# Will this change to a Trainium2 kernel pass its check?

The kernel runs 3 model parts in a row (internvit, dcn, santa) on the 8 cores of one Trainium2 chip. It is written with Tile and Bass and kept as a source tree under src/, which a build step joins into one file. The check builds it, runs it in the instruction-level simulator with the race detector on, and compares the outputs with a reference. The source before the change passes.

## The change

~~~diff
--- a/src/common/exchange.py
+++ b/src/common/exchange.py
@@ -8,13 +8,16 @@
         self.sem, self.broadcasts, self.single, self.sources = sem, 0, Counter(), []
 class Line:
     def __init__(self, tc, cc):
-        self.tc, self.cc, self.used = tc, cc, 0
+        self.tc, self.cc, self.used, self.groups = tc, cc, 0, 0
         self.keep_count()
-    def _sem(self):
+    def _sem(self, own=False):
+        if own:
+            self.groups += 1
+            return self.cc.sems[-self.groups]
         self.used += 1
-        return self.cc.sems[self.used - 1]
+        return self.cc.sems[(self.used - 1) % (len(self.cc.sems) - 2)]
     def keep_count(self):
-        before, self.sent = getattr(self, "sent", None), Group(self._sem())
+        before, self.sent = getattr(self, "sent", None), Group(self._sem(own=True))
         return before
     def settle(self, group=None):
         g = group or self.sent
--- a/src/common/stream.py
+++ b/src/common/stream.py
@@ -1,7 +1,8 @@
 class Stream:
     def __init__(self, tc, arena):
         self.arena = arena
-        self.sems = [tc.alloc_semaphore(f"slot_{i}") for i in range(len(arena.ring))]
+        sems = [tc.alloc_semaphore(f"slot_{i}") for i in range(11)]
+        self.sems = sems + sems[:3] + sems[:5]
         self.keys, self.loads, self.slots, self.marks = [], {}, {}, {}
         self.next = 0
     def plan(self, loads, slots):
--- a/src/santa/mlp.py
+++ b/src/santa/mlp.py
@@ -10,13 +10,11 @@
         for p in (b, c):
             p.within(f)
         ready = statistics(k, f, s, pp[2][:, 1, 256:512], d.st3all)
-        b.product()
         c.turn()
-        b.evacuate()
         norm = Norm(k, f, s, spread(k, f, s, pp[2], *ready), pp[2])
         banks = [pp[i // 2][:, i % 2, :].rearrange("p (m q) -> p m q", m=2) for i in range(4)]
-        f.finish(f.pe.tick(warm(k, pp[0][:, 0, :], 20)), k.c.ones)
-        between = {2: [b.turn], 3: [c.statistics, b.statistics], 5: [c.keep, b.keep]}
+        f.finish(f.pe.tick(warm(k, pp[0][:, 0, :], 12)), k.c.ones)
+        between = {2: [b.product], 3: [b.evacuate, c.statistics], 5: [c.keep, b.turn], 6: [b.statistics], 7: [b.keep]}
         between[10] = [lambda: b.total(b.kept), lambda: c.total(c.kept), b.hidden, c.hidden]
         hid, done = up(k, f, s, norm, banks, between)
         blocks = s.yall[:].rearrange("p r m t -> p (r m) t")
--- a/src/schedule.py
+++ b/src/schedule.py
@@ -10,7 +10,7 @@
 from src.santa import mlp as smlp
 from src.santa.down import reduce
 from src.setup import arrivals, setup
-SEMS = 29
+SEMS = 16
 def run(k):
     v, m, d, s = setup(k)
     pp, tiles = k.arena.pp, arrivals(v, m, d, s)
@@ -82,15 +82,13 @@
     def piece(i):
         n = slice(0, 64 if i else P)
         line.swap((s.got[i][n], s.parts[i][n], "R p s t -> s p R t"))
-    smlp.run_down(k, s, 0)
-    piece(0)
+    for i in range(3):
+        smlp.run_down(k, s, i)
+        piece(i)
     finish.run_others(k, d, s)
     for p in (c, b):
         line.to_first(rows(s, p))
         store(k, s, "1" + p.name)
-    for i in (1, 2):
-        smlp.run_down(k, s, i)
-        piece(i)
     smlp.token_rows(k, s)
     store(k, s, "1A")
     for i in range(3):
--- a/src/setup.py
+++ b/src/setup.py
@@ -10,7 +10,7 @@
 SLOTS = [*range(19), 0, 11, 9]
 def setup(k):
     ins, slots = k.ins, k.stream.sems
-    k.sems = SimpleNamespace(x=slots[10:14], own=[slots[14], slots[4]], w=slots[15:18], early=slots[18], late=slots[9], tail=slots[2], rows=slots[3])
+    k.sems = SimpleNamespace(x=slots[0:4], own=[slots[4], slots[5]], w=slots[5:8], early=slots[8], late=slots[9], tail=slots[5], rows=slots[6])
     k.stream.plan(vit.loads(ins) + dcn.loads(ins) + santa.loads(ins), SLOTS)
     place, over = k.arena.place, k.arena.over_slots
     v, m, d, s = place("vit", vplan.ENTER), place("mlp", vplan.MLP), place("dcn", dplan.PLACES), place("santa", splan.PLACES)
~~~

## Review

The diff cuts the semaphore pool in src/schedule.py from 29 to 16, moves two run_down pieces ahead of finish.run_others, and folds stream semaphores. The question for these lines: how does run(k) order its stages, where is SEMS used, and where do the Line groups and swaps stand?

~~~text
$ cat -n src/schedule.py | sed -n '1,80p'
1	import concourse.bass as bass
2	from src.common import consts
3	from src.common.types import P
4	from src.dcn import cross0, cross1, finish, weights
5	from src.internvit import enter, half_b, ln1, qkv
6	from src.internvit import mlp as vmlp
7	from src.internvit.attend import Attend
8	from src.outputs import store
9	from src.santa import config as santa
10	from src.santa import mlp as smlp
11	from src.santa.down import reduce
12	from src.setup import arrivals, setup
13	SEMS = 29
14	def run(k):
15	    v, m, d, s = setup(k)
16	    pp, tiles = k.arena.pp, arrivals(v, m, d, s)
17	    att = Attend(k, v, (pp[0], pp[3]), [pp[2][:, i, :] for i in range(2)], [pp[1][:, i, :] for i in range(2)])
18	    ln1.padding(k, v)
19	    consts.make(k)
20	    with k.x.line(SEMS, [t[:] for t in tiles]) as line:
21	        internvit(k, line, v, m, d, s, att)
22	        dcn(k, line, m, d, s)
23	        tokens(k, line, m, d, s)
24	def internvit(k, line, v, m, d, s, att):
25	    ln1.statistics(k, v, lambda f, *ready: qkv.prepare(k, f, v, *ready))
26	    line.gather((v.srall[0 : ln1.ROWS], v.sr[0 : ln1.ROWS], "R p c -> S p R c"))
27	    ln1.own_rows(k, v)
28	    enter.run(k, v, att)
29	    enter.to_owners(line, v.mixa, v.gotA)
30	    line.settle()
31	    half_b.run(k, v, m, att)
32	    line.to_sibling(m.hA1[:], m.hA[:])
33	    enter.to_owners(line, v.mixb, v.gotB)
34	    line.settle()
35	    vmlp.first(k, v, m, lambda f: weights.fold(k, f), lambda f: small_loads(k, f, d, s))
36	    vmlp.second_own(k, m)
37	    line.to_sibling(m.hB[:, 1], m.hB[:, 0])
38	    line.settle()
39	    line.to_sibling(m.gA[:], m.sA[:])
40	    vmlp.second_up(k, m)
41	    vmlp.total_a(k, m)
42	    line.gather((d.yT, m.y0A, "R p j q -> S p R j q"))
43	def dcn(k, line, m, d, s):
44	    gather = lambda out, mine: line.gather((out, mine, "R p c -> S p R c"))
45	    swap = lambda p: line.swap((getattr(d, "d2got" + p), getattr(d, "d2p" + p), "R p s c -> s p R c"))
46	    cross0.run(k, d, m)
47	    gather(d.x1allA, d.x1hA), swap("A")
48	    line.settle()
49	    cross1.run_a(k, d, m)
50	    gather(d.stTallA[0:12], d.stTA[0:12]), gather(d.h2allA, d.h2A), gather(d.x1allBC, d.x1hBC)
51	    finish.run_a(k, d, s)
52	    gather(d.st3all[0:12], d.st3T[0:12])
53	    line.gather((s.yall, d.y1T, "R p m t -> S p R m t"))
54	    tokens_sent = line.keep_count()
55	    swap("BC")
56	    others = cross1.others(k, d, m, s)
57	    line.to_sibling(m.gB[:], m.sB[:])
58	    line.settle(tokens_sent)
59	    with k.flows.section("santa_load") as f:
60	        k.stream.behind_sends(f, "sd3")
61	    vmlp.total_b(k, m)
62	    line.to_first(own_rows(s, m, "A"))
63	    smlp.run_up(k, d, s, *others)
64	    gather(d.hsallBC, d.hsBC)
65	def small_loads(k, f, d, s):
66	    b_down = k.ins[santa.N + "b_down"]
67	    weights.load_columns(k, f, d)
68	    own = [(s.bd[:, at : at + n], b_down[bass.ds(k.spid * n + first, n)]) for at, n, first in ((0, 128, 0), (128, 64, 1024), (192, 64, 1536))]
69	    f.finish(weights.load_rows(k, f, d, *own), s.bd)
70	def rows(s, p):
71	    every = s.every1[p.name]
72	    return lambda r: every[0 : p.rows, r], p.y1[0 : p.rows], every
73	def own_rows(s, m, half):
74	    every = s.every0[half]
75	    return lambda r: every[:, r], getattr(m, "y0r" + half)[:], every
76	def tokens(k, line, m, d, s):
77	    a, b, c = d.parts
78	    smlp.own_rows(k, s, m)
79	    line.to_first(own_rows(s, m, "B"))
80	    for what in ("0A", "0B"):
~~~

It showed the stage order: run opens line with SEMS at line 20, and keep_count is called at line 54 with settle at line 58. The lines of tokens past 80 were not shown. The diff's largest change is in the Line class; the question is how settle, the broadcasts and _sem use each semaphore.

~~~text
$ cat -n src/common/exchange.py | sed -n '1,80p'
1	from collections import Counter
2	from contextlib import contextmanager
3	from concourse import mybir
4	from concourse.replica_groups import get_cc_xor_peer_info, get_hbm_peer
5	from src.common.types import CORES, GROUPS
6	class Group:
7	    def __init__(self, sem):
8	        self.sem, self.broadcasts, self.single, self.sources = sem, 0, Counter(), []
9	class Line:
10	    def __init__(self, tc, cc):
11	        self.tc, self.cc, self.used = tc, cc, 0
12	        self.keep_count()
13	    def _sem(self):
14	        self.used += 1
15	        return self.cc.sems[self.used - 1]
16	    def keep_count(self):
17	        before, self.sent = getattr(self, "sent", None), Group(self._sem())
18	        return before
19	    def settle(self, group=None):
20	        g = group or self.sent
21	        if g.single:
22	            for arm in self.tc.SwitchCoreId([mybir.EngineType.Pool], n=128):
23	                self.cc.wait_inc(g.sem, g.broadcasts + g.single[arm.logical], acquire_for_writing=g.sources, block_collective=True)
24	        else:
25	            self.cc.wait_inc(g.sem, g.broadcasts, acquire_for_writing=g.sources, block_collective=True)
26	        g.broadcasts, g.single, g.sources = 0, Counter(), []
27	    def _broadcast(self, items, kind):
28	        sem, g, total = self._sem(), self.sent, 0
29	        for out, mine, pattern in items:
30	            g.broadcasts += self.tc.nc.gpsimd.remote_dma_broadcast_local_sem_inc
31	            g.sources.append(mine[:])
32	            total += self.cc.remote_dma_broadcast_einops(out[:], mine[:], remote_sem=sem, local_sem=g.sem, **{kind: pattern})
33	        self.cc.wait_inc(sem, total, acquire=[out[:] for out, _, _ in items])
34	    def _single(self, arm, to, out, mine, sem):
35	        g = self.sent
36	        g.single[arm] += bin(to["dma_engine_mask"]).count("1")
37	        self.cc.remote_dma(out, mine, remote_sem=sem, local_sem=g.sem, **to)
38	    def gather(self, *items):
39	        self._broadcast(items, "repeat")
40	    def swap(self, *items):
41	        self._broadcast(items, "rearrange")
42	    def to_sibling(self, out, mine):
43	        sem = self._sem()
44	        self.sent.sources.append(mine)
45	        for arm in self.tc.SwitchCoreId([mybir.EngineType.Pool], n=128):
46	            peer = get_hbm_peer(arm.pa)
47	            to = dict(pid=peer.peer_pid, routing_id=peer.peer_routing_id, dma_engine_mask=peer.peer_dma_mask)
48	            self._single(arm.logical, to, out, mine, sem)
49	        self.cc.wait_inc(sem, 16, acquire=[out])
50	    def to_first(self, *items):
51	        sem = self._sem()
52	        self.sent.sources += [mine for _, mine, _ in items]
53	        route = lambda core, rank, node: get_cc_xor_peer_info(core, rank, node_id_4=node)
54	        total = sum(bin(route(r, r, 0).peer_dma_mask).count("1") for r in range(1, CORES))
55	        for arm in self.tc.SwitchCoreId([mybir.EngineType.Pool], n=128):
56	            rank = arm.logical % CORES
57	            if rank:
58	                peer = route(arm.logical, rank, arm.node_id_4)
59	                to = dict(pid=peer.peer_pid, routing_id=peer.peer_routing_id, dma_engine_mask=peer.peer_dma_mask)
60	                for slot, mine, _ in items:
61	                    self._single(arm.logical, to, slot(rank), mine, sem)
62	            else:
63	                self.cc.wait_inc(sem, total * len(items), acquire=[every[:] for _, _, every in items])
64	class Exchange:
65	    def __init__(self, k):
66	        self.k = k
67	    @contextmanager
68	    def line(self, n, outs):
69	        with self.k.tc.collective(replica_groups=GROUPS, sems=n, shared_outs=outs) as cc:
70	            yield Line(self.k.tc, cc)
~~~

The order of run is known from src/schedule.py lines 14 to 80. The diff also folds the slot semaphores of Stream in src/common/stream.py; the question is which slot semaphore each load increments and which count a reader waits for.

~~~text
$ cat -n src/common/stream.py | sed -n '1,70p'
1	class Stream:
2	    def __init__(self, tc, arena):
3	        self.arena = arena
4	        self.sems = [tc.alloc_semaphore(f"slot_{i}") for i in range(len(arena.ring))]
5	        self.keys, self.loads, self.slots, self.marks = [], {}, {}, {}
6	        self.next = 0
7	    def plan(self, loads, slots):
8	        for (key, parts), slot in zip(loads, slots, strict=True):
9	            self.keys.append(key)
10	            self.loads[key], self.slots[key] = parts, slot
11	    def slot(self, key):
12	        return self.arena.ring[self.slots[key]]
13	    def view(self, key, part=0):
14	        at = 0
15	        for i, (_, (a, b)) in enumerate(self.loads[key]):
16	            if i == part:
17	                return self.slot(key)[:, at : at + a * b].rearrange("p (a b) -> p a b", a=a)
18	            at += a * b
19	    def issue(self, flow, upto, credit=None):
20	        flow.sp.wait(credit)
21	        last = self.keys.index(upto)
22	        while self.next <= last:
23	            key = self.keys[self.next]
24	            for part, (src, (a, b)) in enumerate(self.loads[key]):
25	                out, sem = self.view(key, part), self.sems[self.slots[key]]
26	                n = a if key[0] == "s" else 1
27	                for i in range(n):
28	                    rows = slice(a // n * i, a // n * i + a // n)
29	                    self.marks[key] = flow.load(flow.sp, sem, out[:, rows, :], src[:, rows, :], **({"max_dma_last_dim": 1024} if n > 1 else {}))
30	            flow.finish(self.marks[key], self.slot(key))
31	            self.next += 1
32	    def behind_sends(self, flow, upto):
33	        m = flow.pool.tick(flow.pool.eng.memset(self.beat[:], 0.0))
34	        flow.finish(m, self.beat)
35	        self.issue(flow, upto, m)
36	    def ready(self, lane, key):
37	        lane.wait(self.marks[key])
~~~

Line takes one semaphore per gather, swap, to_sibling and to_first, and each Stream slot takes the semaphore at its ring index. Two hazards: remote semaphores repeated after 14 uses, and slot semaphores shared by several loads. The question is what order the lines of src/schedule.py past 80 give the uses of the remote semaphores.

~~~text
$ cat -n src/schedule.py | sed -n '76,125p'
76	def tokens(k, line, m, d, s):
77	    a, b, c = d.parts
78	    smlp.own_rows(k, s, m)
79	    line.to_first(own_rows(s, m, "B"))
80	    for what in ("0A", "0B"):
81	        store(k, s, what)
82	    def piece(i):
83	        n = slice(0, 64 if i else P)
84	        line.swap((s.got[i][n], s.parts[i][n], "R p s t -> s p R t"))
85	    smlp.run_down(k, s, 0)
86	    piece(0)
87	    finish.run_others(k, d, s)
88	    for p in (c, b):
89	        line.to_first(rows(s, p))
90	        store(k, s, "1" + p.name)
91	    for i in (1, 2):
92	        smlp.run_down(k, s, i)
93	        piece(i)
94	    smlp.token_rows(k, s)
95	    store(k, s, "1A")
96	    for i in range(3):
97	        reduce(k, s, i)
98	        y2 = ((s.every2a[i], P, s.y2a[i]), (s.every2b[i], 64, s.y2b[i]))
99	        line.to_first(*((lambda r, e=every, n=n: e[0:n, r], y[0:n], every) for every, n, y in y2))
100	        store(k, s, f"2.{i}")
101	    line.settle()
~~~

Lines 76 to 101 show the pieces, to_first calls and three reduces of tokens, with a settle last; what orders the loads that share a slot semaphore is not shown there. Stream.issue sends loads through flow.load and marks them. The question is whether src/common/flow.py lets two loads on one semaphore be in flight together.

~~~text
$ cat -n src/common/flow.py | sed -n '1,75p'
1	from contextlib import contextmanager
2	ENGINES = ("pe", "act", "dve", "pool", "sp")
3	SETS = 3
4	class Lane:
5	    def __init__(self, eng, sem, section):
6	        self.eng, self.sem, self.section, self.n, self.seen = eng, sem, section, 0, {}
7	    def tick(self, ins):
8	        ins.then_inc(self.sem, 1)
9	        self.n += 1
10	        return (self.sem, self.n, self.section)
11	    def wait(self, *marks):
12	        for mark in marks:
13	            if mark is not None and mark[2] == self.section and self.seen.get(id(mark[0]), 0) < mark[1]:
14	                self.seen[id(mark[0])] = mark[1]
15	                self.eng.wait_ge(mark[0], mark[1])
16	class Flow:
17	    def __init__(self, done, lanes, section):
18	        self.done, self.lanes, self.section, self.loads = done, lanes, section, {}
19	        for name, lane in lanes.items():
20	            setattr(self, name, lane)
21	    def load(self, lane, sem, out, in_, **how):
22	        lane.eng.dma_start(out=out, in_=in_, **how).then_inc(sem, 16)
23	        self.loads[sem] = self.loads.get(sem, 0) + 16
24	        return (sem, self.loads[sem], self.section)
25	    def finish(self, mark, *tensors):
26	        self.done.setdefault(mark[:2], []).extend(t[:] for t in tensors)
27	    def end(self, *tensors, lanes=ENGINES):
28	        for name in lanes:
29	            if self.lanes[name].n:
30	                self.finish((self.lanes[name].sem, self.lanes[name].n), *tensors)
31	class Flows:
32	    def __init__(self, tc):
33	        nc = tc.nc
34	        self.tc, self.count = tc, 0
35	        self.engines = dict(pe=nc.tensor, act=nc.scalar, dve=nc.vector, pool=nc.gpsimd, sp=nc.sync)
36	        shared = dict(pool=tc.alloc_semaphore("pool"), sp=None)
37	        self.sems = [shared | {e: tc.alloc_semaphore(f"{e}{i}") for e in ENGINES[:3]} for i in range(SETS)]
38	    @contextmanager
39	    def section(self, name):
40	        sems = self.sems[self.count % SETS]
41	        self.count += 1
42	        done = {}
43	        flow = Flow(done, {e: Lane(self.engines[e], sems[e], self.count) for e in ENGINES}, self.count)
44	        with self.tc.tile_critical(name=name, done=done):
45	            yield flow
46	            for lane in flow.lanes.values():
47	                if lane.n:
48	                    done.setdefault((lane.sem, lane.n), [])
49	            for sem, n in flow.loads.items():
50	                done.setdefault((sem, n), [])
~~~

Lines 21 to 24 of src/common/flow.py show that nothing there keeps two loads apart: each adds 16 to the count of its semaphore inside one section. The slot hazard turns on which loads one section issues. The question is where issue, behind_sends, ready and k.sems occur in src.

~~~text
$ grep -rnE '\.issue\(|behind_sends|\.ready\(|k\.sems|def loads|stream\.sems|keep_count|beat' src
src/internvit/config.py:12:def loads(ins):
src/internvit/mlp.py:9:        k.stream.behind_sends(f, "su3")
src/internvit/half_b.py:19:        k.stream.behind_sends(f, "d23")
src/internvit/plan.py:39:    "beat": ([1], F32, 76128),
src/internvit/enter.py:9:        k.stream.issue(f, "c0")
src/internvit/ln1.py:12:        v.loaded.append(f.load(f.sp, k.sems.x[i], v.xs[i][:], x[256 * i : 256 * i + 256, :].rearrange("(p t) c -> p t c", t=2)))
src/internvit/ln1.py:16:    xl = f.load(f.act, k.sems.own[0], v.xl[:], x[bass.ds(k.apid * P, P), :])
src/internvit/ln1.py:20:        f.load(f.act, k.sems.early, v.gb[:, i, :], ins[cfg.N + n].rearrange("(p j) -> p j", p=P))
src/internvit/ln1.py:22:        e = f.load(f.act, k.sems.early, v.brow[0:1, b, :], ins[cfg.N + "b_" + n].rearrange("(o c) -> o c", o=1))
src/internvit/ln1.py:25:    weights = [f.load(f.sp, k.sems.w[b], v.wraw[:, b], ins[cfg.N + "w_" + n].rearrange("(p j) c -> p j c", p=P)) for b, n in enumerate("qkv")]
src/internvit/ln1.py:30:    f.finish(k.late.load(f, f.sp, k.sems.late), v.pk1)
src/internvit/ln1.py:36:        k.stream.issue(f, "up0")
src/internvit/ln1.py:40:            own = f.load(f.sp, k.sems.own[1], v.xo[at : at + n, :], rows[bass.ds(k.spid * n, n), :])
src/schedule.py:54:    tokens_sent = line.keep_count()
src/schedule.py:60:        k.stream.behind_sends(f, "sd3")
src/dcn/config.py:4:def loads(ins):
src/dcn/weights.py:7:        k.stream.ready(f.dve, key)
src/dcn/weights.py:11:    f.finish(k.tail.load(f, f.sp, k.sems.tail), d.pk2)
src/dcn/weights.py:15:        mark = f.load(f.sp, k.sems.rows, t, row.partition_broadcast(P))
src/dcn/cross1.py:58:        k.stream.behind_sends(f, "sd0")
src/common/stream.py:32:    def behind_sends(self, flow, upto):
src/common/stream.py:33:        m = flow.pool.tick(flow.pool.eng.memset(self.beat[:], 0.0))
src/common/stream.py:34:        flow.finish(m, self.beat)
src/common/stream.py:35:        self.issue(flow, upto, m)
src/common/exchange.py:12:        self.keep_count()
src/common/exchange.py:16:    def keep_count(self):
src/setup.py:12:    ins, slots = k.ins, k.stream.sems
src/setup.py:13:    k.sems = SimpleNamespace(x=slots[10:14], own=[slots[14], slots[4]], w=slots[15:18], early=slots[18], late=slots[9], tail=slots[2], rows=slots[3])
src/setup.py:27:    k.stream.beat = v.beat
src/santa/config.py:5:def loads(ins):
~~~

The issue points are ln1.py:36 (up0), enter.py:9 (c0), half_b.py:19 (d23), internvit/mlp.py:9 (su3), cross1.py:58 (sd0) and schedule.py:60 (sd3), with k.sems loads in ln1 and weights. The question is which loads, in which order, src/internvit/config.py lists, which fixes the slot of each load.

~~~text
$ grep -rnE '^.*$' src/internvit/config.py
1:N = "internvit_"
2:D, HID = 1024, 2048
3:KB = D // 128
4:POS = 1024
5:HALVES = 2
6:HALF = POS // HALVES
7:HEADS, HEAD = 2, 64
8:OWN = 64
9:EPS = 1e-6
10:SCALE = HEAD**-0.5
11:LATE = [N + n for n in ("ls_a", "b_o", "g_m", "b_m", "b_up", "b_down", "ls_m")]
12:def loads(ins):
13:    rows = lambda n: ins[N + n].rearrange("(k p) c -> p k c", p=128)
14:    out = [(f"wo{j}", [(rows("w_o")[:, 4 * j : 4 * j + 4, :], (4, D))]) for j in range(2)]
15:    out += [(f"up{j}", [(rows("w_up")[:, 4 * (j % 2) : 4 * (j % 2) + 4, D * (j // 2) : D * (j // 2) + D], (4, D))]) for j in range(4)]
16:    out += [(f"down{j}", [(rows("w_down")[:, 4 * j : 4 * j + 4, :], (4, D))]) for j in range(4)]
17:    return out
~~~

The order of the dcn and santa loads, together with SLOTS, fixes their slots, as it does for the internvit list. The question is which keys src/santa/config.py lists, and in how many parts each of them is loaded.

~~~text
$ grep -rnE '\(\(|return|for |load|key|\[\(|range|^[A-Z]' src/santa/config.py
1:N = "santa_"
2:EPS = 1e-5
3:T = 192
4:COLUMNS = [N + n for n in ("g_m", "b_m", "b_up")]
5:def loads(ins):
6:    rows = lambda n: ins[N + n].rearrange("(k p) c -> p k c", p=128)
7:    out = [(f"su{j}", [(rows("w_up")[:, 4 * j : 4 * j + 4, :], (4, 1024))]) for j in range(4)]
8:    return out + [(f"sd{j}", [(rows("w_down")[:, 2 * j : 2 * j + 2, :], (2, 2048))]) for j in range(4)]
~~~

The santa list ends in sd0 to sd3, so the last SLOTS entries 0, 11 and 9 are sd1, sd2 and sd3; the new fold gives slots 0 and 11 one semaphore, both issued in santa_load. The k.sems names also overlap stream slots. The question is which loads src/internvit/ln1.py issues per section.

~~~text
$ cat -n src/internvit/ln1.py | sed -n '1,62p'
1	import concourse.bass as bass
2	from src.internvit import config as cfg
3	from src.common.norm import aggregate
4	from src.common.norm import statistics as statistics_of
5	from src.common.pe import warm
6	from src.common.types import ACT, LOG_EXP, P
7	ROWS = 9
8	DVE_COPIES = (3, 5, 7)
9	def start_loads(k, f, v):
10	    ins, x, v.loaded = k.ins, k.ins[cfg.N + "x"], []
11	    def quarter(i):
12	        v.loaded.append(f.load(f.sp, k.sems.x[i], v.xs[i][:], x[256 * i : 256 * i + 256, :].rearrange("(p t) c -> p t c", t=2)))
13	        f.finish(v.loaded[i], v.xs[i])
14	    k.nc.scalar.preload_act_table_set(LOG_EXP)
15	    k.apid = k.nc.scalar.partition_id()
16	    xl = f.load(f.act, k.sems.own[0], v.xl[:], x[bass.ds(k.apid * P, P), :])
17	    issued = f.act.tick(k.nc.scalar.copy(v.mr[:, 2:3], k.c.turn[:]))
18	    f.finish(issued, k.c.turn)
19	    for i, n in enumerate(("g_a", "b_a")):
20	        f.load(f.act, k.sems.early, v.gb[:, i, :], ins[cfg.N + n].rearrange("(p j) -> p j", p=P))
21	    for b, n in enumerate("qkv"):
22	        e = f.load(f.act, k.sems.early, v.brow[0:1, b, :], ins[cfg.N + "b_" + n].rearrange("(o c) -> o c", o=1))
23	    quarter(0)
24	    f.sp.wait(issued)
25	    weights = [f.load(f.sp, k.sems.w[b], v.wraw[:, b], ins[cfg.N + "w_" + n].rearrange("(p j) c -> p j c", p=P)) for b, n in enumerate("qkv")]
26	    for mark in weights:
27	        f.finish(mark, v.wraw)
28	    for i in range(1, 4):
29	        quarter(i)
30	    f.finish(k.late.load(f, f.sp, k.sems.late), v.pk1)
31	    return xl, e, weights, issued
32	def own_rows(k, v):
33	    x = k.ins[cfg.N + "x"]
34	    pairs = x[0:384, :].rearrange("(n t) c -> t n c", t=2)
35	    with k.flows.section("vit_first_loads") as f:
36	        k.stream.issue(f, "up0")
37	    with k.flows.section("vit_own") as f:
38	        k.spid = k.nc.sync.partition_id()
39	        for at, n, rows in ((0, 24, pairs[1]), (24, 24, pairs[0]), (48, 16, x[384:512, :]), (64, 64, x[512:1024, :])):
40	            own = f.load(f.sp, k.sems.own[1], v.xo[at : at + n, :], rows[bass.ds(k.spid * n, n), :])
41	        f.finish(own, v.xo)
42	def padding(k, v):
43	    with k.flows.section("vit_padding") as f:
44	        f.finish(f.dve.tick(k.nc.vector.memset(v.srall[:], 0.0)), v.srall)
45	def statistics(k, v, work):
46	    nc, c, pp = k.nc, k.c, k.arena.pp
47	    with k.flows.section("vit_statistics") as f:
48	        xl, e, weights, issued = start_loads(k, f, v)
49	        zeroed = f.dve.tick(nc.vector.memset(v.bsel[:], 0.0))
50	        f.finish(f.dve.tick(nc.vector.memset(v.lift[:], 0.0)), v.lift)
51	        fixed_parts(k, f, v)
52	        warm(k, pp[1][:, 0, :], 16)
53	        turn = Turn(k, f, v)
54	        f.pe.wait(v.loaded[0])
55	        turn.block(0)
56	        turn.block(1)
57	        warm(k, pp[1][:, 0, :], 40)
58	        f.dve.wait(statistics_of(k, f, v.st6, v.xl, 2, xl))
59	        m = aggregate(k, f, [v.mr[:, 0:2]], [v.st6[:]])
60	        f.act.wait(m)
61	        m = f.act.tick(nc.scalar.activation(v.lnv[:], v.mr[:, 1:2], ACT.Ln, bias=c.eps6[:]))
62	        f.act.wait(m, issued)
~~~

In src/internvit/ln1.py the loads of vit_statistics use distinct sets in the new map (x 0 to 3, own 4, w 5 to 7, early 8, late 9), and own 5 falls in another section, vit_own. The sd1 and sd2 sharing stays open. The question is how docs treats done counts and reuse of one semaphore across sections.

~~~text
$ grep -rnE 'tile_critical|out.of.order|semaphore race|[Ss]emaphore.*(race|ambig|reuse|different)|done=|wait_inc' docs
(library or docs, not printed)
~~~

The docs grep pointed to docs/trainium-docs/programming-models/02-tile.md around lines 140 to 165: in a section with done=, listed values are relative to its entry, and this core's increments of a listed semaphore are held behind those of the section before. The question is what that page asks of a kernel's listed values within a section.

~~~text
$ cat -n docs/trainium-docs/programming-models/02-tile.md | sed -n '138,188p'
(library or docs, not printed)
~~~

Lines 147 and 157 of 02-tile.md showed both; item 1 of its list for the kernel asks that each tile be finished at its listed value. No wait in stream.py:22-31 holds sd2 behind sd1. The question is where src/santa reads sd1 and sd2, and in which order.

~~~text
$ grep -rnE 'sd|\.view\(|def (run_down|run_up|product|evacuate|turn|statistics|keep|up|down)|matmul|section\(|range\(|pp\[' src/santa
src/santa/down.py:3:PIECES = ((range(0, 8), 128), (range(8, 12), 64), (range(12, 16), 64))
src/santa/down.py:4:def down(k, f, s, i, banks):
src/santa/down.py:6:    w = [k.stream.view(f"sd{j}") for j in range(4)]
src/santa/down.py:12:        z = f.pe.tick(accumulate(k, bank, ((w[j // 2][:, j % 2, m * P : (m + 1) * P], s.hid[:, j, :]) for j in range(8))))
src/santa/down.py:14:        for h in (n % 2,) if width == P else range(2):
src/santa/down.py:24:    nc, pair, got, own = k.nc, k.arena.pp[2 + i % 2], s.got[i], []
src/santa/down.py:27:    with k.flows.section(f"santa_reduce{i}") as f:
src/santa/down.py:30:            shares = [(got[0:width, r, t], ident) for r in range(8)] + [(s.res[:, i, t], s.select[:] if i else k.c.ident[:])]
src/santa/config.py:6:    rows = lambda n: ins[N + n].rearrange("(k p) c -> p k c", p=128)
src/santa/config.py:7:    out = [(f"su{j}", [(rows("w_up")[:, 4 * j : 4 * j + 4, :], (4, 1024))]) for j in range(4)]
src/santa/config.py:8:    return out + [(f"sd{j}", [(rows("w_down")[:, 2 * j : 2 * j + 2, :], (2, 2048))]) for j in range(4)]
src/santa/mlp.py:7:def run_up(k, d, s, b, c):
src/santa/mlp.py:9:    with k.flows.section("santa_up") as f:
src/santa/mlp.py:12:        ready = statistics(k, f, s, pp[2][:, 1, 256:512], d.st3all)
src/santa/mlp.py:16:        norm = Norm(k, f, s, spread(k, f, s, pp[2], *ready), pp[2])
src/santa/mlp.py:17:        banks = [pp[i // 2][:, i % 2, :].rearrange("p (m q) -> p m q", m=2) for i in range(4)]
src/santa/mlp.py:18:        f.finish(f.pe.tick(warm(k, pp[0][:, 0, :], 20)), k.c.ones)
src/santa/mlp.py:22:        blocks = s.yall[:].rearrange("p r m t -> p (r m) t")
src/santa/mlp.py:27:        f.finish(norm.last, pp[2], s.mv)
src/santa/mlp.py:29:        f.finish(hid, pp[0], pp[1], s.hid, k.tail.cols)
src/santa/mlp.py:30:        f.finish(c.summed, pp[3])
src/santa/mlp.py:31:        f.finish(done, s.h, *(k.stream.slot(f"su{j}") for j in range(4)))
src/santa/mlp.py:34:    with k.flows.section("vit_rows") as f:
src/santa/mlp.py:35:        f.finish(turn_own(k, f, vm.y0B, vm.y0rB, s.every0["B"], k.arena.pp[2][:, 0, :]), k.arena.pp[2])
src/santa/mlp.py:36:def run_down(k, s, i):
src/santa/mlp.py:38:    with k.flows.section(f"santa_down{i}") as f:
src/santa/mlp.py:39:        z, out = down(k, f, s, i, [pp[j // 2][:, j % 2, :] for j in range(4)])
src/santa/mlp.py:41:            f.finish(m, pp[0], pp[1])
src/santa/mlp.py:42:        f.finish(z, s.hid, *(k.stream.slot(f"sd{j}") for j in range(4)))
src/santa/mlp.py:45:    with k.flows.section("santa_tokens") as f:
src/santa/mlp.py:46:        for n in range(4):
src/santa/mlp.py:48:            bank = pp[n // 2][:, n % 2, :].bitcast(BF16)[0:96, :]
src/santa/mlp.py:49:            blocks = [s.yall[:, j // 2, j % 2, 96 * b : 96 * b + 96] for j in range(8 * g, 8 * g + 8)]
src/santa/mlp.py:50:            t = f.pe.tick(turn(k, [bank[:, P * i : P * i + P] for i in range(8)], blocks))
src/santa/mlp.py:54:            f.finish(m, s.every1["A"], pp[0], pp[1])
src/santa/plan.py:5:    **{f"y2{h}{i}": ([128 if i == 0 else 64], BF16, 57344 + 512 * "ab".index(h) + (0, 256, 384)[i]) for h in "ab" for i in range(3)},
src/santa/plan.py:29:    1: {f"every2{h}{i}": ([8, 128 if i == 0 else 64], BF16, 4096 * "ab".index(h) + (0, 2048, 3072)[i]) for h in "ab" for i in range(3)},
src/santa/up.py:4:def statistics(k, f, s, bank, rows):
src/santa/up.py:8:    m = aggregate(k, f, [s.mv[0:96, b, :] for b in range(2)], [stall[:, :, b, :] for b in range(2)])
src/santa/up.py:15:    for i in range(2):
(50 lines in all)
~~~

src/santa/down.py lines 6 and 12 show the matmuls reading sd0 to sd3 in order, so sd1 is read before sd2; mlp.py:7-31 was shown only in part, leaving the banks of b.product open. The question for the check is whether the shared semaphore of sd1 and sd2 in santa_load fires ahead of the open hazards.

## Verdict

1. The change folds Line semaphores from 29 to 16 and ring semaphores from 19 to 11, remaps k.sems, moves b's steps into the up loop and moves two run_down calls.
2. Before, each slot had its own semaphore. Now slots 11 to 13 use 0 to 2, and slots 14 to 18 use 0 to 4.
3. SLOTS ends in 0, 11, 9, and src/santa/config.py:8 ends in sd0 to sd3. So sd1 lies in slot 0 and sd2 in slot 11: both use semaphore 0.
4. cross1.py:58 issues up to sd0; schedule.py:60 issues sd1, sd2 and sd3 in one section, santa_load. stream.py:26-29 splits each into a = 2 DMAs of 16, so sd1 is listed at 2*16 = 32 and sd2 at 32+32 = 64 (flow.py:21-24).
5. stream.py:22-31 has no wait between these loads. down.py:12 reads sd1 before sd2, so its wait for 32 can be met by increments of sd2's DMAs while sd1 is incomplete. This hazard weighs most and likely fires.
6. Within vit_statistics and within vit_own the new k.sems numbers do not meet (ln1.py:12-40); across the two, w[0] and own[1] share semaphore 5.
7. Open: Line repeats after 14 uses, although gathers lie between; the two keep_count groups take separate semaphores. The banks of b.product, and run_down ahead of finish.run_others, were not closed either. They weigh less.

Forecast: semaphore race.

## The check

~~~text
tile_stack_internvit_dcn_santa.py: 37 modules, 1787 lines
E   concourse.bass_interp.WorkerRaceCondition: Worker process crashed during simulation: 2 (exit code 1), 3 (exit code 1), 4 (exit code 1), 5 (exit code 1), 6 (exit code 1), 7 (exit code 1), 8 (exit code 1)
E   Worker 2 raised bass_rust.SemaphoreRace: PE (I-4370) waits for semaphore $111 slot_0 >= 144, which can be met by SP (I-3683) (incremented it to 128), SP (I-3684) (incremented it to 144) and also by SP (I-3685) (incremented it to 160), SP (I-3686) (incremented it to 176): on hardware the wait may pass after either.
E   (The other workers' errors are in this exception's `raised`, and on stderr.)
1 failed
~~~

## Finding the cause

The check showed PE waiting on slot_0 for 144, with SP increments to 128, 144, 160 and 176, which fits sd1 and sd2 sharing semaphore 0. The question is which loads the dcn list places at slots 10 to 13, since a new pairing touches slots 11 to 13.

~~~text
$ grep -rnE '^.*$' src/dcn/config.py
1:N = "dcn_"
2:EPS = 1e-5
3:COLUMNS = [N + n for n in ("b_c0", "b_c1", "b_d1", "b_d2")]
4:def loads(ins):
5:    rows = lambda n: ins[N + n].rearrange("(k p) c -> p k c", p=128)
6:    out = [(n, [(rows("w_" + n), (16, 256))]) for n in ("c0", "d1", "c1")]
7:    return out + [("d23", [(rows("w_d2"), (2, 1024)), (rows("w_d3"), (8, 256))])]
~~~

The dcn list holds c0, d1, c1 and d23, so slots 11 to 13 belong to d1, c1 and d23, and they are issued together by half_b.py:19. The question is whether any further load on a slot semaphore exists in src that could fall into the same sections.

~~~text
$ grep -rnE '\.load\(|dma_start|load_(rows|columns)\(|slots\[|sems\[' src
src/outputs.py:5:    rows = lambda out, in_: eng.dma_start(out=out, in_=in_, cond=pid == 0)
src/internvit/ln1.py:12:        v.loaded.append(f.load(f.sp, k.sems.x[i], v.xs[i][:], x[256 * i : 256 * i + 256, :].rearrange("(p t) c -> p t c", t=2)))
src/internvit/ln1.py:16:    xl = f.load(f.act, k.sems.own[0], v.xl[:], x[bass.ds(k.apid * P, P), :])
src/internvit/ln1.py:20:        f.load(f.act, k.sems.early, v.gb[:, i, :], ins[cfg.N + n].rearrange("(p j) -> p j", p=P))
src/internvit/ln1.py:22:        e = f.load(f.act, k.sems.early, v.brow[0:1, b, :], ins[cfg.N + "b_" + n].rearrange("(o c) -> o c", o=1))
src/internvit/ln1.py:25:    weights = [f.load(f.sp, k.sems.w[b], v.wraw[:, b], ins[cfg.N + "w_" + n].rearrange("(p j) c -> p j c", p=P)) for b, n in enumerate("qkv")]
src/internvit/ln1.py:30:    f.finish(k.late.load(f, f.sp, k.sems.late), v.pk1)
src/internvit/ln1.py:40:            own = f.load(f.sp, k.sems.own[1], v.xo[at : at + n, :], rows[bass.ds(k.spid * n, n), :])
src/schedule.py:67:    weights.load_columns(k, f, d)
src/schedule.py:69:    f.finish(weights.load_rows(k, f, d, *own), s.bd)
src/dcn/weights.py:10:def load_columns(k, f, d):
src/dcn/weights.py:11:    f.finish(k.tail.load(f, f.sp, k.sems.tail), d.pk2)
src/dcn/weights.py:12:def load_rows(k, f, d, *more):
src/dcn/weights.py:15:        mark = f.load(f.sp, k.sems.rows, t, row.partition_broadcast(P))
src/common/params.py:13:            mark = f.load(lane, sem, self.raw[self.at[name] : self.at[name] + src.shape[0], :], src)
src/common/flow.py:22:        lane.eng.dma_start(out=out, in_=in_, **how).then_inc(sem, 16)
src/common/flow.py:40:        sems = self.sems[self.count % SETS]
src/common/flow.py:43:        flow = Flow(done, {e: Lane(self.engines[e], sems[e], self.count) for e in ENGINES}, self.count)
src/common/stream.py:5:        self.sems = sems + sems[:3] + sems[:5]
src/common/stream.py:11:            self.loads[key], self.slots[key] = parts, slot
src/common/stream.py:13:        return self.arena.ring[self.slots[key]]
src/common/stream.py:26:                out, sem = self.view(key, part), self.sems[self.slots[key]]
src/common/stream.py:30:                    self.marks[key] = flow.load(flow.sp, sem, out[:, rows, :], src[:, rows, :], **({"max_dma_last_dim": 1024} if n > 1 else {}))
src/common/exchange.py:16:            return self.cc.sems[-self.groups]
src/common/exchange.py:18:        return self.cc.sems[(self.used - 1) % (len(self.cc.sems) - 2)]
src/setup.py:13:    k.sems = SimpleNamespace(x=slots[0:4], own=[slots[4], slots[5]], w=slots[5:8], early=slots[8], late=slots[9], tail=slots[5], rows=slots[6])
~~~

The section in half_b that issues d1, c1 and d23 is the other side of a new pairing. The question is whether half_b holds another load in its section.

~~~text
$ cat -n src/internvit/half_b.py | sed -n '1,40p'
1	from src.internvit import config as cfg
2	from src.internvit.norm2 import Half
3	from src.common.pe import blocks, turn, warm
4	from src.common.types import BF16, P, wide
5	def prepare(k, f, v, m, psum):
6	    nc = k.nc
7	    col = lambda n: k.late.block(cfg.N + n, 8)
8	    t = f.pe.tick(turn(k, [psum[:, j, :] for j in range(cfg.KB)], blocks(v.xo[:], cfg.KB)))
9	    nc.vector.tensor_mul(m.db[:], col("b_down"), col("ls_m"))
10	    d = f.dve.tick(nc.vector.tensor_mul(m.ob[:], col("b_o"), col("ls_a")))
11	    f.dve.wait(t, d)
12	    xb = f.dve.tick(nc.vector.tensor_add(v.xb[:], psum, wide(m.ob[:], P)))
13	    f.finish(t, v.xo)
14	    f.finish(xb, v.xb, m.ob)
15	    return t, xb
16	def run(k, v, m, att):
17	    pp = k.arena.pp
18	    with k.flows.section("vit_half_b") as f:
19	        k.stream.behind_sends(f, "d23")
20	        xt, xb = prepare(k, f, v, m, pp[3][:, 1, :].bitcast(BF16).rearrange("p (k q) -> p k q", k=8))
21	        a = Half(k, f, v, m, "A", pp[0][:, 1, 0:128], f.dve)
22	        banks = [pair[:, 0, 0:256].rearrange("p (k q) -> p k q", k=4) for pair in (pp[0], pp[3])]
23	        f.dve.wait(xb)
24	        half = lambda i: [lambda: a.project(banks[i], range(4 * i, 4 * i + 4)), lambda: a.residual(range(4 * i, 4 * i + 4))]
25	        att.stage(f, 3, False, v.mixb, {0: half(0), 2: half(1), 5: [a.mean, a.center], 7: [a.variance]}, 1)
26	        att.invert(f, 3, 0)
27	        att.invert(f, 3, 1)
28	        a.finish()
29	        att.divide(f, 3, v.mixb)
30	        a.carry()
31	        f.pe.tick(warm(k, pp[3][:, 0, :], 36))
32	        f.finish(att.mixfree[1], v.mixb, v.rc, pp[1])
33	        f.finish(att.exps[att.blocks - 1], pp[2])
34	        f.finish(a.projected, k.stream.slot("wo0"), k.stream.slot("wo1"))
35	        f.finish(a.rsm, pp[0], k.c.eps6)
36	        f.finish(a.sqm, m.xhA)
37	        f.finish(a.carried, m.x2A, m.cA, m.db, k.late.cols, pp[3])
38	        f.end(pp[3], lanes=("pe",))
39	        f.finish(a.varied, m.xhA, m.sqA, m.rsA, k.c.ones, v.gotA, k.c.ident, v.qa, v.ka, v.va, v.pT)
40	        f.finish(a.h, m.rsA)
~~~

Slot semaphores are taken at stream.py:26 and through setup.py:13, and half_b issues d1, c1 and d23 with no load of its own beside them in lines 16 to 40. The question for the run is whether pairing slots 11 to 13 with semaphores 1 to 3 clears the race.

The message names PE waiting for slot_0 >= 144, reached by SP increments to 128 and 144 and also by those to 160 and 176. These are likely sd1 (slot 0, two DMAs of 16) and sd2 (slot 11, two DMAs of 16). The changed src/common/stream.py:5 builds sems + sems[:3] + sems[:5], so index 11 is again sems[0]. schedule.py:60 issues sd1, sd2 and sd3 in the one section santa_load; stream.py:22-31 puts no wait between them. Parts of sd2 can thus raise the count to 144 while sd1 is incomplete, and down.py:12 reads sd1 on that wait. With sems[1:4], slots 0, 11 and 9 take the three semaphores 0, 1 and 9.

~~~diff
--- a/src/common/stream.py
+++ b/src/common/stream.py
@@ -2,7 +2,7 @@
     def __init__(self, tc, arena):
         self.arena = arena
         sems = [tc.alloc_semaphore(f"slot_{i}") for i in range(11)]
-        self.sems = sems + sems[:3] + sems[:5]
+        self.sems = sems + sems[1:4] + sems[:5]
         self.keys, self.loads, self.slots, self.marks = [], {}, {}, {}
         self.next = 0
     def plan(self, loads, slots):
~~~

The race on slot_0 should go away: sd1, sd2 and sd3 count on semaphores 0, 1 and 9, and d1, c1 and d23 on 1, 2 and 3. The check likely passes; the banks of b.product and the reordered run_down were not read and could still fail.

~~~text
tile_stack_internvit_dcn_santa.py: 37 modules, 1787 lines
E   concourse.bass_interp.WorkerRaceCondition: Worker process crashed during simulation: 2 (exit code 1), 6 (exit code 1), 7 (exit code 1), 8 (exit code 1)
E   Worker 2 raised bass_rust.RaceCondition: Multi-core race on timed_kernel/santa3_got2_242: prior op issued by core 1, current op issued by core 5 (detected on core 1)
E   WRITE(timed_kernel/santa3_got2_242) without proper synchronization with prior op READ(timed_kernel/dcn3_x1allBC_227) which is core 1 PE instruction #1596, but this WRITE is only synchronized with core 1 PE instructions through #1524.
E   Prior Instruction I-3534 :  PE Matmult out=[dt.float32@pp0_set+128:[[1024, 128], [1, 128]]] in=[dt.bfloat16@timed_kernel/dcn3_x1allBC_227_set+4992:[[5120, 128], [1, 128]], dt.bfloat16@timed_kernel/ring12_106_set+3968:[[4096, 128], [1, 128]]] start_tensor_calc=False stop_tensor_calc=True tile_size=(128, 128) tile_position=(0, 0)  update:S[pe2]++1 layer=timed_kernel
E   Current Instruction I-4569 :  PL RemoteDMABroadcastHostgenTriggerAnt wait:S[collective_10_88]>=16 out=[dt.bfloat16@timed_kernel/santa3_got2_242_set:[[1536, 64], [1, 1536]]] in=[dt.bfloat16@timed_kernel/santa4_part2_249_set:[[1536, 64], [1, 1536]]] contiguous_bytes=384 remote_sem=129 remote_sem_name=collective_7_88 local_sem_update=SyncUpdate(sync_type='semaphore', id=136, ant_name='collective_14_88', update_mode='sem-add-imm', update_value=16, update_reg=None) src_stride_d=384 src_stride_i=262144 src_stride_j=0 dst_stride_s=384 dst_stride_i=262144 dst_stride_j=0 dim_i=64 dim_j=1 dst_shared=False cce=0 cce_dtype=0 replica_group_size=8 port_peer_only=False  layer=timed_kernel
E   Prior READ AP: PhysicalAccessPattern(ap=[[5120, 128], [1, 128]], offset=4992, dtype=dt.bfloat16, dynamic_ap_info=None, memref='timed_kernel/dcn3_x1allBC_227', memsetref='timed_kernel/dcn3_x1allBC_227_set', shape_register=None, bass_ap=None)
E   Current WRITE AP: PhysicalAccessPattern(ap=[[1536, 64], [1, 192]], offset=960, dtype=dt.bfloat16, dynamic_ap_info=None, memref='timed_kernel/santa3_got2_242', memsetref='timed_kernel/santa3_got2_242_set', shape_register=None, bass_ap=None)
E   Shadow view of prior READ:810
E   Shadow view of current WRITE:1928
E   Prior Instruction Traceback:
E     File "test_sim_stack_internvit_dcn_santa.py", line 1161, in test_tile_stack_internvit_dcn_santa
E       _rtest()
E     File "test_sim_stack_internvit_dcn_santa.py", line 867, in test_tile_stack_internvit_dcn_santa
E       _ret = tile_stack_internvit_dcn_santa_kernel(tc, ins, outs)
E     File "src/main.py:23, in tile_stack_internvit_dcn_santa_kernel
E       schedule__run(k)
E     File "src/schedule.py:22, in schedule__run
E       schedule__dcn(k, line, m, d, s)
E     File "src/schedule.py:56, in schedule__dcn
E       others = dcn_cross1__others(k, d, m, s)
E     File "src/dcn/cross1.py:89, in dcn_cross1__others
E       c.within(f).product()
E     File "src/dcn/cross1.py:19, in product
E       self.z = dcn_cross0__product(k, f, self.z1, k.stream.view("c1"), lambda j: p.x1all[:, j // 2, j % 2, :], 16)
E     File "src/dcn/cross0.py:9, in dcn_cross0__product
E       ins = common_pe__accumulate(k, bank[:, m, :], ((w[:, j, m * common_types__P : (m + 1) * common_types__P], rhs(j)) for j in range(n)))
E     File "src/common/pe.py:5, in common_pe__accumulate
E       ins = k.nc.tensor.matmul(out, lhs, rhs, start=i == 0, stop=i == len(terms) - 1, **flags)
E   Current Instruction Traceback:
E     File "test_sim_stack_internvit_dcn_santa.py", line 1161, in test_tile_stack_internvit_dcn_santa
E       _rtest()
E     File "test_sim_stack_internvit_dcn_santa.py", line 867, in test_tile_stack_internvit_dcn_santa
E       _ret = tile_stack_internvit_dcn_santa_kernel(tc, ins, outs)
E     File "src/main.py:23, in tile_stack_internvit_dcn_santa_kernel
E       schedule__run(k)
E     File "src/schedule.py:23, in schedule__run
E       schedule__tokens(k, line, m, d, s)
E     File "src/schedule.py:87, in schedule__tokens
E       piece(i)
E     File "src/schedule.py:84, in piece
...
E       trigger = self.tc.nc.gpsimd.remote_dma_broadcast_einops(
E     File "concourse/bass.py", line 830, in remote_dma_broadcast_einops
E   (The other workers' errors are in this exception's `raised`, and on stderr.)
1 failed
~~~

The run showed no slot_0 race any more; it stops on core 5's swap of got2 writing bytes where core 1 still reads x1allBC in c.product. The moved piece calls of src/schedule.py are the suspect. The question is where got and parts lie in src/santa/plan.py and which santa tiles share those bytes.

~~~text
$ cat -n src/santa/plan.py | sed -n '1,50p'
1	from src.common.types import BF16, F32
2	PLACES = {
3	    "part0": ([8, 192], BF16, 51200),
4	    "part1": ([8, 192], BF16, 54272),
5	    **{f"y2{h}{i}": ([128 if i == 0 else 64], BF16, 57344 + 512 * "ab".index(h) + (0, 256, 384)[i]) for h in "ab" for i in range(3)},
6	    "bd": ([256], BF16, 72640),
7	    "hid": ([8, 192], BF16, 77824),
8	    "yall": ([8, 2, 192], BF16, 81920),
9	}
10	OVER_Y = {"every0A": ([8, 512], BF16, 0)}
11	OVER_UP = {
12	    "every1B": ([8, 2, 256], BF16, 0),
13	    "got2": ([8, 192], BF16, 8192),
14	    "select": ([64], BF16, 11264),
15	    "mv": ([2, 2], F32, 11392),
16	    "rs": ([2], F32, 11424),
17	    "res": ([3, 192], BF16, 11456),
18	    "every1C": ([8, 1, 256], BF16, 19392),
19	    "tt": ([4, 192], F32, 24512),
20	}
21	OVER_TT = {
22	    "part2": ([8, 192], BF16, 24512),
23	}
24	OVER_SLOTS = {
25	    6: {"got0": ([8, 192], BF16, 0), "got1": ([8, 192], BF16, 3072)},
26	    7: {"every0B": ([8, 512], BF16, 0)},
27	    8: {"h": ([16, 192], BF16, 0)},
28	    11: {"every1A": ([2, 2048], BF16, 0)},
29	    1: {f"every2{h}{i}": ([8, 128 if i == 0 else 64], BF16, 4096 * "ab".index(h) + (0, 2048, 3072)[i]) for h in "ab" for i in range(3)},
30	}
~~~

The result shows got2 under OVER_UP, where every1B and every1C also lie, while got0 and got1 lie in slot 6. Who shares the bytes is answered for santa only. The question is which dcn tiles lie over the OVER_UP bytes.

~~~text
$ grep -rnE '[A-Za-z0-9]+.*: \(\[|^[A-Z_]+ =|^    [0-9]+: \{' src/dcn/plan.py
2:PER = {"A": 24, "B": 24, "C": 16}
5:PLACES = {
6:    "yT": ([8, 8, 64], BF16, 0),
9:    "x1hA": ([384], BF16, 65536),
10:    "x1hBC": ([640], BF16, 66304),
12:    "gn": ([256], BF16, 69632),
13:    "bn": ([256], BF16, 70144),
14:    "bd3": ([256], BF16, 70656),
15:    "y1T": ([2, 192], BF16, 71168),
16:    "stA": ([12], F32, 71936),
17:    "st3": ([12], F32, 72000),
18:    "stTA": ([96], F32, 58880),
19:    "st3T": ([96], F32, 65024),
20:    "pk2": ([128], BF16, 72192),
21:    "cols2": ([47], F32, 72448),
24:    "bc0": ([2], F32, 77728),
25:    "d2gotA": ([8, 192], BF16, 77824),
26:    "x1allA": ([8, 384], BF16, 81920),
28:OVER_UP = {
29:    "x1allBC": ([8, 640], BF16, 0),
30:    "h2allA": ([8, 192], BF16, 10240),
31:    "hsallBC": ([8, 178], F32, 13696),
32:    "d2gotBC": ([8, 320], BF16, 19392),
33:    "d2pA": ([8, 192], BF16, 24512),
34:    "d2pBC": ([8, 320], BF16, 27584),
36:OVER_WO = {"stTallA": ([8, 96], F32, 0), "st3all": ([8, 96], F32, 3072)}
39:    "xpA": ([2, 256], F32, 4096),
40:    "xpB": ([2, 256], F32, 6144),
42:LATER = {
44:    "h2A": ([192], BF16, 43520),
45:    "hsBC": ([178], F32, 43968),
46:    "xpC": ([1, 256], F32, 63488),
~~~

The plan pages give the bytes; the time of each tile is set by the code that writes and reads it. The error places the unordered read in c.product of others in src/dcn/cross1.py. The question is where src/setup.py places x1allBC, the tile of that read, relative to got2.

~~~text
$ cat -n src/setup.py | sed -n '10,60p'
10	SLOTS = [*range(19), 0, 11, 9]
11	def setup(k):
12	    ins, slots = k.ins, k.stream.sems
13	    k.sems = SimpleNamespace(x=slots[0:4], own=[slots[4], slots[5]], w=slots[5:8], early=slots[8], late=slots[9], tail=slots[5], rows=slots[6])
14	    k.stream.plan(vit.loads(ins) + dcn.loads(ins) + santa.loads(ins), SLOTS)
15	    place, over = k.arena.place, k.arena.over_slots
16	    v, m, d, s = place("vit", vplan.ENTER), place("mlp", vplan.MLP), place("dcn", dplan.PLACES), place("santa", splan.PLACES)
17	    more = [(d, place("dcn2", dplan.LATER)), (d, over("dcn3", dplan.OVER_UP, 2, 4)), (d, over("dcn4", dplan.OVER_C0, 10)), (d, over("dcn5", dplan.OVER_WO, 1))]
18	    more += [(s, place("santa2", splan.OVER_Y)), (s, over("santa3", splan.OVER_UP, 2, 4)), (s, over("santa4", splan.OVER_TT, 2, 4))]
19	    more += [(s, over(f"santa_{n}", places, n)) for n, places in splan.OVER_SLOTS.items()]
20	    for layer, tensors in more:
21	        vars(layer).update(vars(tensors))
22	    for n in ("y2a", "y2b", "every2a", "every2b"):
23	        setattr(s, n, [getattr(s, n + i) for i in "012"])
24	    s.got, s.parts = [s.got0, s.got1, s.got2], [s.part0, s.part1, s.part2]
25	    d.parts = [Part(d, *p) for p in PARTS]
26	    s.every0, s.every1 = ({p: getattr(s, n + p) for p in parts} for n, parts in (("every0", "AB"), ("every1", "ABC")))
27	    k.stream.beat = v.beat
28	    v.xs = [getattr(v, f"xs{i}") for i in range(4)]
29	    k.late = Pack(k, vit.LATE, v.pk1, v.cols1, v.cols1b)
30	    k.tail = Pack(k, dcn.COLUMNS + santa.COLUMNS, d.pk2, d.cols2)
31	    return v, m, d, s
32	def arrivals(v, m, d, s):
33	    parts = [d.yT, *(getattr(d, n + p) for n in ("x1all", "d2got") for p in ("A", "BC")), d.h2allA, d.hsallBC, d.stTallA, d.st3all]
34	    return [v.srall, v.gotA, v.gotB, m.hA1, m.hB, m.gA, m.gB, *parts, s.yall, *s.every0.values(), *s.every1.values(), *s.got, *s.every2a, *s.every2b]
~~~

The order of hsBC, gathered at schedule.py line 64, against c.product likely decides when a sender knows that a core has ended its read of x1allBC. The question is what src/dcn/finish.py reads and waits for.

~~~text
$ cat -n src/dcn/finish.py | sed -n '1,60p'
1	from src.common.norm import aggregate, from_rows, inverse_root, to_rows
2	from src.common.pe import accumulate, blocks, turn, warm
3	from src.common.types import ALU, BF16, LOG_EXP, P
4	def normalize(k, f, d, p, stall, *ready):
5	    nc, r = k.nc, slice(0, p.rows)
6	    xp, mv, rs = p.xp[r], p.mv[r], p.rs[r]
7	    f.dve.wait(*ready)
8	    m = aggregate(k, f, [mv[:, b, :] for b in range(p.blocks)], [stall[r, :, b, :] for b in range(p.blocks)])
9	    root = inverse_root(k, f, rs, mv[:, :, 1], k.c.eps5[r], m)
10	    f.dve.wait(m)
11	    for b in range(p.blocks):
12	        ins = nc.vector.scalar_tensor_tensor(xp[:, b, :], xp[:, b, :], mv[:, b, 0:1], d.gn[r], ALU.subtract, ALU.mult)
13	    return f.dve.tick(ins), root
14	def deep(k, f, d, p, b, bank, ready, *free):
15	    w3, out, r = k.stream.view("d23", 1), bank[0 : p.rows, 0:256], slice(0, p.rows)
16	    f.pe.wait(*free)
17	    biases = [(k.c.ident[:, r], t[:]) for t in (d.bn, d.bd3)]
18	    z = f.pe.tick(accumulate(k, out, biases + [(p.h2all[:, j, p.block(b)], w3[:, j, :]) for j in range(8)]))
19	    f.dve.wait(z, *ready)
20	    return f.dve.tick(k.nc.vector.scalar_tensor_tensor(p.y1[r, b, :], p.xp[r, b, :], p.rs[r, b : b + 1], out, ALU.mult, ALU.add)), z
21	def keep(k, f, p, every, made):
22	    f.dve.wait(made)
23	    m = f.dve.tick(k.nc.vector.tensor_copy(every[0 : p.rows, 0], p.y1[0 : p.rows]))
24	    f.finish(m, every, p.y1)
25	def rows(k, f, d, p, banks, every):
26	    ready = normalize(k, f, d, p, p.stall)
27	    for b in range(p.blocks):
28	        m, z = deep(k, f, d, p, b, banks[b], ready)
29	    f.finish(m, p.xp, p.hsall_tile, p.mv, p.rs, d.gn, p.y1)
30	    f.finish(z, p.hsall_tile, d.bn, d.bd3, k.c.ident, k.stream.slot("d23"))
31	    keep(k, f, p, every, m)
32	    return m
33	def run_a(k, d, s):
34	    nc, pp, p = k.nc, k.arena.pp, d.parts[0]
35	    with k.flows.section("dcn_tokens") as f:
36	        bank = [pp[0][:, i, 0:P].bitcast(BF16).rearrange("p (m q) -> p m q", m=2) for i in range(2)]
37	        warm(k, pp[2][:, 1, :], 16)
38	        stall, s1 = from_rows(k, f, pp[2][:, 0, :], d.stTallA[0:12])
39	        ready = normalize(k, f, d, p, stall, s1)
40	        f.finish(s1, d.stTallA, k.c.identf)
41	        f.finish(f.pe.tick(warm(k, pp[2][:, 1, :], 16)), k.c.ones)
42	        made = [deep(k, f, d, p, b, pp[1][:, b, :], ready) for b in range(2)]
43	        for b, (m, z) in enumerate(made):
44	            f.pe.wait(m)
45	            t = f.pe.tick(turn(k, [bank[b][:, i, 0:96] for i in range(2)], blocks(p.y1[0:96, b, :], 2)))
46	            f.dve.wait(m)
47	            sm = f.dve.tick(nc.vector.bn_stats(d.st3[0:96, 6 * b : 6 * b + 6], p.y1[0:96, b, :]))
48	            f.act.wait(t)
49	            ym = f.act.tick(nc.scalar.copy(d.y1T[:, :, p.block(b)], bank[b][:, :, 0:96]))
50	        s3, turned = to_rows(k, f, pp[2][:, 1, :], d.st3[0:96, :], d.st3T[0:12, :], sm)
51	        f.finish(s3, d.st3T, pp[2])
52	        f.finish(turned, d.st3)
53	        f.finish(ym, d.y1T, pp[0])
54	        f.finish(m, pp[1], p.xp, p.mv, p.rs, d.gn, k.c.eps5)
55	        f.finish(sm, p.y1)
56	        f.finish(t, p.y1, k.c.ident)
57	        f.finish(z, p.hsall_tile, d.bn, d.bd3, k.stream.slot("d23"))
58	def run_others(k, d, s):
59	    pp = k.arena.pp
60	    with k.flows.section("dcn_rows") as f:
~~~

The finish.py lines show rows finishing p.hsall_tile behind deep, which reads p.h2all and writes p.y1, and src/schedule.py puts run_others after the gather of hsBC; dcn plan puts x1allBC at offset 0 and santa puts got2 at 8192 of the same slots. The question for the run is whether piece 2 behind run_others is ordered.

Core 5's swap writes got2 on core 1 while core 1's c.product still reads x1allBC. setup.py lines 17 and 18 place dcn3 and santa3 over the same slots: x1allBC is 8 * 640 * 2 = 10240 bytes from 0, and got2 starts at 8192, so they overlap. The changed loop in tokens sends all three pieces ahead of finish.run_others. Before, piece 2 came behind it; run_others reads hsallBC (schedule.py:64, gathered after smlp.run_up), and hsBC is likely made after both products, so a sender then knew that the other cores had left x1allBC. That order is lost for piece 2. got0 and got1 lie in slot 6 (src/santa/plan.py:25), outside these bytes, so pieces 0 and 1 can stay early.

~~~diff
--- a/src/schedule.py
+++ b/src/schedule.py
@@ -82,13 +82,15 @@
     def piece(i):
         n = slice(0, 64 if i else P)
         line.swap((s.got[i][n], s.parts[i][n], "R p s t -> s p R t"))
-    for i in range(3):
+    for i in range(2):
         smlp.run_down(k, s, i)
         piece(i)
     finish.run_others(k, d, s)
     for p in (c, b):
         line.to_first(rows(s, p))
         store(k, s, "1" + p.name)
+    smlp.run_down(k, s, 2)
+    piece(2)
     smlp.token_rows(k, s)
     store(k, s, "1A")
     for i in range(3):
~~~

With run_down 2 and piece 2 behind finish.run_others and the two to_first sends, the write to got2 should follow the arrival of hsallBC, and the race with x1allBC should go. The check likely passes; the banks of b's moved steps in run_up remain unread.

~~~text
tile_stack_internvit_dcn_santa.py: 37 modules, 1789 lines
Relative error of output 0 in the simulator: 2.665e-03
Relative error of output 1 in the simulator: 4.486e-03
Relative error of output 2 in the simulator: 5.110e-03
1 passed
~~~

The fix was run again with one part left out at a time (lines of the changed kernel):
- src/common/stream.py:5: needed; without it: E   concourse.bass_interp.WorkerRaceCondition: Worker process crashed during simulation: 1 (exit code 1), 2 (exit code 1), 3 (exit code 1), 4 (exit code 1), 6 (exit code 1), 8 (exit code 1)
- src/schedule.py:85: needed; without it: E   concourse.bass_interp.WorkerRaceCondition: Worker process crashed during simulation: 1 (exit code 1), 3 (exit code 1), 4 (exit code 1), 5 (exit code 1), 6 (exit code 1), 7 (exit code 1), 8 (exit c
- src/schedule.py:92: needed; without it: E   concourse.bass_interp.WorkerFailure: Worker process crashed during simulation: 1 (exit code 1), 2 (exit code 1), 3 (exit code 1), 6 (exit code 1), 8 (exit code 1)

## Why

The change gave ring slots 0 and 11 one semaphore, slot_0 (src/common/stream.py). In santa_load, sd1 and sd2 count there with no wait between them; SemaphoreRace showed PE's wait for 144 could also be met by increments to 160 and 176, likely sd2's. With sems[1:4], which also moved slots 12 and 13, the next printed error no longer named slot_0.

The first try slipped by leaving piece 2 ahead of finish.run_others: got2 starts at byte 8192, inside x1allBC's 10240 bytes, and RaceCondition named both. Putting run_down 2 and piece 2 behind run_others passed; the arrival of hsallBC likely gives the order, but the runs do not isolate this.

In these runs, sd1 and sd2 on one semaphore, or piece 2 ahead of run_others, failed; separate semaphores with piece 2 behind run_others held.

Read before the verdict: src/schedule.py:1-80, src/common/exchange.py:1-80, src/common/stream.py:1-70, src/schedule.py:76-125, src/common/flow.py:1-75, src/internvit/ln1.py:1-62, docs/trainium-docs/programming-models/02-tile.md:138-188.
